# Will this change to a Trainium2 kernel pass its check?

The kernel runs 3 model parts in a row (sana, mpt1b, qwenmoe) on the 8 cores of one Trainium2 chip. It is written with Tile and Bass and kept as a source tree under src/, which a build step joins into one file. The check builds it, runs it in the instruction-level simulator with the race detector on, and compares the outputs with a reference. The source before the change passes.

## The change

~~~diff
--- a/src/common/consts.py
+++ b/src/common/consts.py
@@ -1,4 +1,5 @@
 import numpy as np
+from src.common import norm
 from src.common.arena import SIDE
 from src.common.kit import BF, F32, P
 from src.common.pe import flip
@@ -12,7 +13,7 @@
     "ident": ("keep", 0, (P, P), BF),
     "ones": ("keep", 256, (P, P), BF),
     "cols": ("keep", 512, (P, 80), F32),
-    "eps": ("keep", 832, (P, 2), F32),
+    "eps": ("keep", 832, (P, 4), F32),
     "vecs": ("keep", 864, (ROWS, P), BF),
     "smask": ("keep", 1120, (P, 132), BF),
 }
@@ -32,6 +33,8 @@
     for i, e in enumerate(EPS):
         last = nc.vector.memset(b["eps"][:, i : i + 1], e)
     last.then_inc(k.sem("const"), 1)
+    nc.vector.memset(b["eps"][:, 2:3], -0.5).then_inc(k.sem("const"), 1)
+    norm.HALF[0] = b["eps"][:, 2:3]
     nc.scalar.wait_ge(k.sem("const"), 1)
     for name, row, length in VECTORS:
         whole, source = length // P, k.ins[name]
--- a/src/common/ln_cols.py
+++ b/src/common/ln_cols.py
@@ -21,7 +21,7 @@
     v, a, mv = k.sem(s.tag + "_v"), k.sem(s.tag + "_a"), b[s.tag + "mv"]
     nc.vector.wait_ge(arrival(k, s.tag, i), 16)
     nc.vector.bn_aggr(mv[:, i, :], b[s.tag + "got"][:, i].rearrange("p r s -> p (r s)")).then_inc(v, 1)
-    nc.scalar.wait_ge(v, i + 1)
+    nc.gpsimd.wait_ge(v, i + 1)
     root, scratch = b[s.tag + "r"][:, i : i + 1], b[s.tag + "tmp"][:, i : i + 1]
     inverse_root(nc, root, scratch, mv[:, i, 1:2], b["eps"][:, 0:1], a, 2 * i)
     nc.vector.wait_ge(a, 2 * i + 2)
--- a/src/common/ln_rows.py
+++ b/src/common/ln_rows.py
@@ -19,7 +19,7 @@
     stats(nc, b[s.tag + "st"][:, i], rows, s.piece).then_inc(v, 1)
     nc.vector.wait_ge(v, 2 * i + 1)
     nc.vector.bn_aggr(mv[:, i, :], b[s.tag + "st"][:, i].rearrange("p c s -> p (c s)")).then_inc(v, 1)
-    nc.scalar.wait_ge(v, 2 * i + 2)
+    nc.gpsimd.wait_ge(v, 2 * i + 2)
     out, scratch = b[s.tag + "r"][:, i : i + 1], b[s.tag + "tmp"][:, i : i + 1]
     inverse_root(nc, out, scratch, mv[:, i, 1:2], b["eps"][:, s.eps : s.eps + 1], a, 2 * i)
 def normalize(k, s, i, rows, out):
--- a/src/common/norm.py
+++ b/src/common/norm.py
@@ -1,10 +1,11 @@
-from src.common.kit import ACT
+from src.common.kit import ACT, ALU
+HALF=[None]
 def stats(nc, out, rows, width):
     for c in range(rows.shape[1] // width):
         last = nc.vector.bn_stats(out[:, c, :], rows[:, c * width : (c + 1) * width])
     return last
 def inverse_root(nc, out, scratch, var, eps, sem, count, scale=1.0):
-    nc.scalar.activation(scratch, var, ACT.Ln, bias=eps, scale=scale).then_inc(sem, 1)
-    nc.scalar.wait_ge(sem, count + 1)
-    nc.scalar.activation(out, scratch, ACT.Exp, scale=-0.5).then_inc(sem, 1)
+    nc.gpsimd.tensor_scalar(scratch, var, eps, None, ALU.add).then_inc(sem, 1)
+    nc.gpsimd.wait_ge(sem, count + 1)
+    nc.gpsimd.tensor_tensor(out, scratch, HALF[0][0:var.shape[0], :], op=ALU.pow).then_inc(sem, 1)
 
--- a/src/qwenmoe/project.py
+++ b/src/qwenmoe/project.py
@@ -19,7 +19,9 @@
     rows = b["m.y1_0"][0:ROWS].rearrange("p r c -> p (r c)")
     nc.scalar.wait_ge(arrival(k, "y1", 0), 16)
     nc.scalar.activation(b["q.z"][:], rows, ACT.Square, accum_out=b["q.ss"][:]).then_inc(a, 1)
-    nc.scalar.wait_ge(a, 1)
+    nc.vector.wait_ge(a, 1)
+    nc.vector.tensor_scalar(b["q.ss"][:], b["q.ss"][:], 1.0 / DIM, None, ALU.mult).then_inc(k.sem("rms_m"), 1)
+    nc.gpsimd.wait_ge(k.sem("rms_m"), 1)
     inverse_root(nc, b["q.root"][:], b["q.ln"][:], b["q.ss"][:], b["eps"][0:ROWS, EPS : EPS + 1], a, 1, scale=1.0 / DIM)
     nc.vector.wait_ge(a, 3)
     nc.vector.tensor_scalar(b["q.z"][:], rows, b["q.root"][:], None, ALU.mult).then_inc(k.sem("rms_z"), 1)
~~~

## Review

The change moves the inverse square root from the scalar engine to gpsimd and adds a constant after a semaphore increment. In src/qwenmoe/project.py, who waits on rms_a, and in what order?

~~~text
$ cat -n src/qwenmoe/project.py | sed -n '1,70p'
1	from src.common.exchange import arrival
2	from src.common.kit import ACT, ALU, BF, P
3	from src.common.norm import inverse_root
4	from src.common.pe import chain, flip
5	from src.common.stream import filled
6	from src.qwenmoe.config import ANGLE_PARTS, BIAS_PARTS, CHUNKS, COLS, DIM, EPS, G_A, QK, RMS, ROWS, TOKENS, V
7	def load(k):
8	    nc, b, i = k.nc, k.buf, k.ins
9	    for j, name in enumerate("qkv"):
10	        source = i[f"qwenmoe_b_{name}"][:].unsqueeze(0)
11	        nc.scalar.dma_start(out=b["q.brow"][0:1, COLS * j : COLS * (j + 1)], in_=source).then_inc(k.sem("q.brow"), 16)
12	    for name in ("cos", "sin"):
13	        source = i["qwenmoe_" + name][:, :].to_broadcast([TOKENS, 64])
14	        nc.scalar.dma_start(out=b["q." + name][:], in_=source).then_inc(k.sem("q.angles"), 16)
15	    nc.sync.wait_ge(k.sem("red_v"), 2)
16	    nc.sync.dma_start(out=b["q.res"][:], in_=b["m.ys"][1:ROWS:2, 0, :]).then_inc(k.sem("q.res"), 16)
17	def norm(k):
18	    nc, b, a = k.nc, k.buf, k.sem("rms_a")
19	    rows = b["m.y1_0"][0:ROWS].rearrange("p r c -> p (r c)")
20	    nc.scalar.wait_ge(arrival(k, "y1", 0), 16)
21	    nc.scalar.activation(b["q.z"][:], rows, ACT.Square, accum_out=b["q.ss"][:]).then_inc(a, 1)
22	    nc.scalar.wait_ge(a, 1)
23	    inverse_root(nc, b["q.root"][:], b["q.ln"][:], b["q.ss"][:], b["eps"][0:ROWS, EPS : EPS + 1], a, 1, scale=1.0 / DIM)
24	    nc.vector.wait_ge(a, 3)
25	    nc.vector.tensor_scalar(b["q.z"][:], rows, b["q.root"][:], None, ALU.mult).then_inc(k.sem("rms_z"), 1)
26	    bank = k.bank[4 + RMS % 3][:].bitcast(BF)
27	    nc.tensor.wait_ge(k.sem("rms_z"), 1)
28	    nc.tensor.wait_ge(k.free[4 + RMS % 3], RMS // 3)
29	    blocks = [b["q.z"][:, P * c : P * (c + 1)] for c in range(CHUNKS)]
30	    flip(nc, bank, blocks, b["ident"], pitch=ROWS).then_inc(k.full[4 + RMS % 3], 1)
31	    nc.vector.wait_ge(k.full[4 + RMS % 3], RMS // 3 + 1)
32	    gain = b["cols"][:, G_A : G_A + CHUNKS].unsqueeze(2).to_broadcast([P, CHUNKS, ROWS])
33	    turned = bank[:, 0 : CHUNKS * ROWS].rearrange("p (c t) -> p c t", c=CHUNKS)
34	    nc.vector.tensor_tensor(b["q.h"][:], turned, gain, op=ALU.mult).then_inc(k.free[4 + RMS % 3], 1)
35	def project(k):
36	    nc, b = k.nc, k.buf
37	    nc.tensor.wait_ge(k.free[4 + RMS % 3], RMS // 3 + 1)
38	    nc.tensor.wait_ge(k.sem("q.brow"), 16 * BIAS_PARTS)
39	    for n, names in ((QK, "qk"), (V, "v")):
40	        nc.tensor.wait_ge(k.free[n % 4], n // 4)
41	        for g, name in enumerate(names):
42	            nc.tensor.wait_ge(filled(k, "q.w" + name), 16)
43	            pairs = [(b["q.h"][:, c, 1:ROWS:2], b["q.w" + name][:, c, :]) for c in range(CHUNKS)]
44	            at = COLS * "qkv".index(name)
45	            pairs.append((b["ones"][0:1, 0:TOKENS], b["q.brow"][0:1, at : at + COLS]))
46	            last = chain(nc, k.bank[n % 4][0:TOKENS, COLS * g : COLS * (g + 1)], pairs)
47	        last.then_inc(k.full[n % 4], 1)
48	    nc.vector.wait_ge(k.full[QK % 4], QK // 4 + 1)
49	    flat = b["q.qk"][:].rearrange("t g s e -> t (g s e)")
50	    nc.vector.tensor_copy(flat, k.bank[QK % 4][0:TOKENS, :]).then_inc(k.free[QK % 4], 1)
51	    nc.scalar.wait_ge(k.full[V % 4], V // 4 + 1)
52	    nc.scalar.copy(b["q.v"][:], k.bank[V % 4][0:TOKENS, 0:COLS]).then_inc(k.free[V % 4], 1)
53	def rotate(k):
54	    nc, b, v = k.nc, k.buf, k.sem("rot_v")
55	    eight = lambda x: b[x][:].rearrange("t g s e -> t (g s) e")
56	    nc.vector.wait_ge(k.sem("q.angles"), 16 * ANGLE_PARTS)
57	    nc.vector.wait_ge(k.free[QK % 4], QK // 4 + 1)
58	    for out, angle in (("q.c", "q.cos"), ("q.s", "q.sin")):
59	        nc.vector.tensor_tensor(eight(out), eight("q.qk"), b[angle][:].unsqueeze(1).to_broadcast([TOKENS, 8, 64]), op=ALU.mult).then_inc(v, 1)
60	    nc.vector.wait_ge(v, 2)
61	    c, s, rot = b["q.c"], b["q.s"], b["q.rot"]
62	    nc.vector.tensor_tensor(rot[:, :, 0, :], c[:, :, 0, :], s[:, :, 1, :], op=ALU.subtract).then_inc(v, 1)
63	    nc.vector.tensor_tensor(rot[:, :, 1, :], c[:, :, 1, :], s[:, :, 0, :], op=ALU.add).then_inc(v, 1)
64	    nc.vector.wait_ge(v, 4)
65	    nc.vector.tensor_copy(b["q.qb"][:], rot[:, 0:2].rearrange("t g s e -> t (g s e)")).then_inc(v, 1)
~~~

The use of inverse_root in src/qwenmoe/project.py is line 23. How do the column norms order the mv, tmp and r tiles in src/common/ln_cols.py, and which gpsimd instructions stand around the moved ones?

~~~text
$ cat -n src/common/ln_cols.py | sed -n '1,60p'
1	from dataclasses import dataclass
2	from src.common.exchange import arrival, gather_rows
3	from src.common.kit import ACT, ALU
4	from src.common.norm import inverse_root, stats
5	from src.common.outbox import turn_out
6	@dataclass(frozen=True)
7	class ColumnNorm:
8	    tag: str
9	    cols: int
10	    first: int
11	    blocks: tuple
12	    gain: int
13	    bias: int | None
14	def share(k, s, i, x):
15	    nc, b, sem = k.nc, k.buf, k.sem(s.tag + "_s")
16	    stats(nc, b[s.tag + "st"][:, i], x, s.cols).then_inc(sem, 1)
17	    nc.gpsimd.wait_ge(sem, i + 1)
18	    gather_rows(k, b[s.tag + "got"][:, i], b[s.tag + "st"][:, i, 0, :], arrival(k, s.tag, i))
19	def normalize(k, s, i, x, z):
20	    nc, b = k.nc, k.buf
21	    v, a, mv = k.sem(s.tag + "_v"), k.sem(s.tag + "_a"), b[s.tag + "mv"]
22	    nc.vector.wait_ge(arrival(k, s.tag, i), 16)
23	    nc.vector.bn_aggr(mv[:, i, :], b[s.tag + "got"][:, i].rearrange("p r s -> p (r s)")).then_inc(v, 1)
24	    nc.scalar.wait_ge(v, i + 1)
25	    root, scratch = b[s.tag + "r"][:, i : i + 1], b[s.tag + "tmp"][:, i : i + 1]
26	    inverse_root(nc, root, scratch, mv[:, i, 1:2], b["eps"][:, 0:1], a, 2 * i)
27	    nc.vector.wait_ge(a, 2 * i + 2)
28	    if i >= 2:
29	        m = s.first + i - 2
30	        nc.vector.wait_ge(k.full[4 + m % 3], m // 3 + 1)
31	    half = z[:, i % 2, 0 : s.cols]
32	    nc.vector.tensor_scalar(half, x, mv[:, i, 0:1], root, ALU.subtract, ALU.mult).then_inc(k.sem(s.tag + "_z"), 1)
33	def turn(k, s, i, z, outs):
34	    nc, b = k.nc, k.buf
35	    m = s.first + i
36	    nc.tensor.wait_ge(k.sem(s.tag + "_z"), i + 1)
37	    bank = turn_out(k, m, z[:, i % 2, :], s.blocks)
38	    nc.scalar.wait_ge(k.full[4 + m % 3], m // 3 + 1)
39	    for g, w in enumerate(s.blocks):
40	        gain = b["cols"][0:w, s.gain + g : s.gain + g + 1]
41	        bias = 0.0 if s.bias is None else b["cols"][0:w, s.bias + g : s.bias + g + 1]
42	        last = nc.scalar.activation(outs[g], bank[0:w, 128 * g : 128 * g + 128], ACT.Identity, bias=bias, scale=gain)
43	    last.then_inc(k.free[4 + m % 3], 1)
44	    nc.gpsimd.wait_ge(k.free[4 + m % 3], m // 3 + 1)
~~~

How do the row norms in src/common/ln_rows.py order the mv, tmp and r tiles, and which engine reads r and after which wait?

~~~text
$ cat -n src/common/ln_rows.py | sed -n '1,60p'
1	from dataclasses import dataclass
2	from src.common.kit import ACT, ALU, BF, P
3	from src.common.norm import inverse_root, stats
4	from src.common.pe import flip
5	@dataclass(frozen=True)
6	class RowNorm:
7	    tag: str
8	    piece: int
9	    eps: int
10	    first: int
11	    groups: tuple
12	    width: int
13	    gain: int
14	    bias: int | None
15	def measure(k, s, i, rows):
16	    nc, b = k.nc, k.buf
17	    v, a = k.sem(s.tag + "_v"), k.sem(s.tag + "_a")
18	    mv = b[s.tag + "mv"]
19	    stats(nc, b[s.tag + "st"][:, i], rows, s.piece).then_inc(v, 1)
20	    nc.vector.wait_ge(v, 2 * i + 1)
21	    nc.vector.bn_aggr(mv[:, i, :], b[s.tag + "st"][:, i].rearrange("p c s -> p (c s)")).then_inc(v, 1)
22	    nc.scalar.wait_ge(v, 2 * i + 2)
23	    out, scratch = b[s.tag + "r"][:, i : i + 1], b[s.tag + "tmp"][:, i : i + 1]
24	    inverse_root(nc, out, scratch, mv[:, i, 1:2], b["eps"][:, s.eps : s.eps + 1], a, 2 * i)
25	def normalize(k, s, i, rows, out):
26	    nc, b = k.nc, k.buf
27	    nc.vector.wait_ge(k.sem(s.tag + "_a"), 2 * i + 2)
28	    mean, root = b[s.tag + "mv"][:, i, 0:1], b[s.tag + "r"][:, i : i + 1]
29	    nc.vector.tensor_scalar(out, rows, mean, root, ALU.subtract, ALU.mult).then_inc(k.sem(s.tag + "_z"), 1)
30	def turn(k, s, i, rows, h):
31	    nc, b = k.nc, k.buf
32	    nc.tensor.wait_ge(k.sem(s.tag + "_z"), i + 1)
33	    for g, chunks in enumerate(s.groups):
34	        m = s.first + 3 * i + g
35	        bank = k.bank[4 + m % 3][:].bitcast(BF)
36	        if m >= 3:
37	            nc.tensor.wait_ge(k.free[4 + m % 3], m // 3)
38	        blocks = [rows[:, P * c : min(P * (c + 1), s.width)] for c in chunks]
39	        flip(nc, bank, blocks, b["ident"]).then_inc(k.full[4 + m % 3], 1)
40	        engine = nc.vector if g else nc.scalar
41	        engine.wait_ge(k.full[4 + m % 3], m // 3 + 1)
42	        for j, c in enumerate(chunks):
43	            w = blocks[j].shape[1]
44	            out, source = h[0:w, c, :], bank[0:w, P * j : P * (j + 1)]
45	            gain = b["cols"][0:w, s.gain + c : s.gain + c + 1]
46	            bias = None if s.bias is None else b["cols"][0:w, s.bias + c : s.bias + c + 1]
47	            if not g:
48	                last = nc.scalar.activation(out, source, ACT.Identity, bias=0.0 if bias is None else bias, scale=gain)
49	            elif bias is None:
50	                last = nc.vector.tensor_scalar(out, source, gain, None, ALU.mult)
51	            else:
52	                last = nc.vector.tensor_scalar(out, source, gain, bias, ALU.mult, ALU.add)
53	        last.then_inc(k.free[4 + m % 3], 1)
54	def wait_turned(k, s, i):
55	    for g in range(3):
56	        m = s.first + 3 * i + g
57	        k.nc.tensor.wait_ge(k.free[4 + m % 3], m // 3 + 1)
~~~

The lines show these hazards: gpsimd order and cycles, the new semaphore rms_m, pow on gpsimd, and reads of the new half column. Which gpsimd instructions and waits does src/ hold, and where, as neighbours of the moved ones?

~~~text
$ grep -rnE gpsimd src
src/mpt1b/down.py:27:        nc.gpsimd.wait_ge(k.free[n % 4], n // 4 + 1)
src/mpt1b/down.py:29:        nc.gpsimd.wait_ge(k.sem("m.credit"), 16)
src/mpt1b/down.py:40:        nc.gpsimd.wait_ge(v, 1)
src/mpt1b/down.py:42:    nc.gpsimd.wait_ge(v, 2 * i + 2)
src/mpt1b/attend.py:60:        nc.gpsimd.wait_ge(k.free[n % 4], n // 4 + 1)
src/qwenmoe/attend.py:90:    nc.gpsimd.wait_ge(k.free[4 + m % 3], m // 3 + 1)
src/qwenmoe/out.py:17:    nc.gpsimd.wait_ge(k.free[n % 4], n // 4 + 1)
src/qwenmoe/out.py:19:    nc.gpsimd.wait_ge(arrival(k, "y2", 0), 16)
src/qwenmoe/keys.py:10:    k.nc.gpsimd.dma_start(out=k.buf["q.delta"][:].rearrange("p b m -> p (b m)"), in_=source).then_inc(k.sem("delta"), 16)
src/sana/down.py:13:    nc.gpsimd.wait_ge(k.free[n % 4], n // 4 + 1)
src/sana/mix.py:37:    nc.gpsimd.wait_ge(k.free[4 + m % 3], m // 3 + 1)
src/sana/up.py:27:    nc.gpsimd.wait_ge(k.free[4 + m % 3], m // 3 + 1)
src/schedule.py:93:    k.nc.gpsimd.wait_ge(k.sem("door"), 16)
src/schedule.py:157:        k.nc.gpsimd.wait_ge(k.free[4 + m % 3], m // 3 + 1)
src/schedule.py:159:        k.nc.gpsimd.wait_ge(exchange.arrival(k, "y0", t), 16)
src/schedule.py:160:    k.nc.gpsimd.wait_ge(k.sem("sent"), 16 * (SANA_SENDS + MPT_SENDS))
src/schedule.py:197:        k.nc.gpsimd.wait_ge(exchange.arrival(k, "y1", i), 16)
src/schedule.py:203:    k.nc.gpsimd.wait_ge(exchange.arrival(k, "y1", 2), 16)
src/schedule.py:204:    k.nc.gpsimd.wait_ge(k.sem("sent"), 16 * (SANA_SENDS + MPT_SENDS + TAIL_SENDS + 2))
src/common/section.py:15:        k.nc.gpsimd.nop().then_inc(end, 1)
src/common/consts.py:28:    nc.gpsimd.dma_start(out=b["ident"][:], in_=k.table["eye"][:, :]).then_inc(k.sem("ident"), 16)
src/common/consts.py:29:    nc.gpsimd.dma_start(out=b["smask"][:], in_=k.table["smask"][:, :]).then_inc(k.sem("smask"), 16)
src/common/exchange.py:7:    k.nc.gpsimd.remote_sem_update_broadcast(k.sem("door"), k.sem("sent"), bir_kernel_barrier=GROUP)
src/common/exchange.py:9:    return k.nc.gpsimd.remote_dma_broadcast_einops(dst, src, remote_sem=sem, local_sem=k.sem("sent"), **pattern)
src/common/exchange.py:17:    k.nc.gpsimd.remote_sem_update_broadcast(k.sem(name), k.sem("sent"))
src/common/ln_cols.py:17:    nc.gpsimd.wait_ge(sem, i + 1)
src/common/ln_cols.py:44:    nc.gpsimd.wait_ge(k.free[4 + m % 3], m // 3 + 1)
~~~

How does lib/ restrict the pow operation, by engine or by kind of instruction?

~~~text
$ grep -rnE '\bpow\b|\.pow\b' lib/concourse
(library or docs, not printed)
~~~

The moved work joins gpsimd waits in src/schedule.py. In which order does src/schedule.py emit stages?

~~~text
$ cat -n src/schedule.py | sed -n '1,75p'
1	from contextlib import ExitStack
2	from src.common import acts, consts, exchange, stream
3	from src.common.arena import open_arena, place
4	from src.common.kit import Kit, P
5	from src.common.section import section
6	from src.mpt1b import alibi, attend, qkv
7	from src.mpt1b import config as mpt
8	from src.mpt1b import down as m_down
9	from src.mpt1b import ln_in as m_ln_in
10	from src.mpt1b import ln_mid as m_ln_mid
11	from src.mpt1b import out as m_out
12	from src.mpt1b import plan as m_plan
13	from src.mpt1b import up as m_up
14	from src.qwenmoe import attend as q_attend
15	from src.qwenmoe import keys
16	from src.qwenmoe import out as q_out
17	from src.qwenmoe import plan as q_plan
18	from src.qwenmoe import project as q_project
19	from src.sana import down, ln_in, ln_mid, mix, out, plan, project, state, up
20	SANA_SENDS = 1 + 4 * 8
21	MPT_SENDS = 3 * 3
22	TAIL_SENDS = 3 * 2 + 1
23	def store_rows(k, out, t, name):
24	    k.nc.sync.dma_start(out=k.outs[out][t * P : (t + 1) * P, :], in_=name.rearrange("p r c -> p (r c)"))
25	def run(tc, ins, outs):
26	    with ExitStack() as stack:
27	        k = Kit(tc, ins, outs)
28	        open_arena(stack, k)
29	        consts.tables(k)
30	        alibi.table(k)
31	        keys.table(k)
32	        for buffers in (consts.BUFFERS, plan.BUFFERS, m_plan.BUFFERS, m_plan.MLP_BUFFERS, q_plan.EARLY_BUFFERS, q_plan.BUFFERS):
33	            place(k, buffers)
34	        first = plan.loads(k)
35	        m_first, m_ups, m_downs = m_plan.loads(k)
36	        q_keys, q_first, q_last = q_plan.loads(k)
37	        stream.place_loads(k, [*first, *m_first, *q_keys, *m_ups, *m_downs, *q_first, *q_last])
38	        with section(k, "rows"):
39	            sana_loads(k, [*first, *m_first])
40	            sana(k)
41	            for i in range(3):
42	                m_ln_in.keep_residual(k, i)
43	            stream.issue(k, [*q_keys, *m_ups, *m_downs[0:2]])
44	            mpt_attention(k)
45	            m_up.wait_input(k, k.nc.sync)
46	            stream.issue(k, [*m_downs[2:4], *q_first])
47	        with section(k, "mlp"):
48	            mpt_mlp(k)
49	        for t in range(4):
50	            store_rows(k, 0, t, k.buf["y0"][:, t])
51	        with section(k, "tokens"):
52	            qwen_scores(k, q_last)
53	        for i in range(2):
54	            store_rows(k, 1, i, k.buf[f"m.y1_{i}"])
55	        with section(k, "decode"):
56	            qwen_mix(k)
57	        store_rows(k, 1, 2, k.buf["m.y1_2"])
58	        k.nc.sync.dma_start(out=outs[2][:, :], in_=k.buf["q.y2"][:].rearrange("t r c -> t (r c)"))
59	def sana_loads(k, loads):
60	    exchange.open_doors(k)
61	    ln_in.load(k, 0)
62	    ln_in.load(k, 1)
63	    k.core = k.nc.sync.partition_id()
64	    k.head0 = plan.first_column(k.nc.sync, k.core)
65	    stream.issue(k, loads[0:2])
66	    project.load_head_rows(k)
67	    ln_in.load(k, 2)
68	    ln_in.load(k, 3)
69	    stream.issue(k, loads[2:3])
70	    out.load(k)
71	    stream.issue(k, loads[3:])
72	    consts.load(k)
73	    project.load_column_rows(k)
74	    alibi.load(k)
75	    keys.load(k)
~~~

consts.load, which sets HALF, is called at src/schedule.py line 72. Which stages stand before and after the gpsimd door wait at line 93?

~~~text
$ cat -n src/schedule.py | sed -n '76,150p'
76	def sana(k):
77	    acts.use(k, acts.LOG_EXP)
78	    state.clear(k)
79	    ln_mid.clear(k)
80	    up.clear(k)
81	    ln_in.measure(k, 0)
82	    ln_in.normalize(k, 0)
83	    ln_in.measure(k, 1)
84	    consts.turn_vectors(k)
85	    ln_in.turn(k, 0)
86	    for t in range(4):
87	        if t < 3:
88	            ln_in.normalize(k, t + 1)
89	            ln_in.turn(k, t + 1)
90	        if t < 2:
91	            ln_in.measure(k, t + 2)
92	        project.keys_values(k, t)
93	    k.nc.gpsimd.wait_ge(k.sem("door"), 16)
94	    project.query(k, 0)
95	    state.gather(k)
96	    project.query(k, 1)
97	    project.turn_query(k, 0)
98	    mix.attend(k, 0)
99	    project.query(k, 2)
100	    mix.turn(k, 0)
101	    project.turn_query(k, 1)
102	    mix.attend(k, 1)
103	    project.query(k, 3)
104	    mix.turn(k, 1)
105	    project.turn_query(k, 2)
106	    mix.attend(k, 2)
107	    project.turn_query(k, 3)
108	    mix.turn(k, 2)
109	    mix.attend(k, 3)
110	    mix.turn(k, 3)
111	    alibi.make(k)
112	    for t in range(3):
113	        out.step(k, t)
114	    ln_mid.normalize(k, 0)
115	    ln_mid.turn(k, 0)
116	    out.step(k, 3)
117	    for t in range(1, 4):
118	        ln_mid.normalize(k, t)
119	        ln_mid.turn(k, t)
120	    acts.use(k, acts.GELU)
121	    for t in range(4):
122	        up.step(k, t)
123	        if t:
124	            up.turn(k, t - 1)
125	    up.turn(k, 3)
126	    acts.use(k, acts.LOG_EXP)
127	    for i in range(4):
128	        down.step(k, i)
129	def mpt_attention(k):
130	    m_ln_in.measure(k, 0)
131	    m_ln_in.normalize(k, 0)
132	    m_ln_in.turn(k, 0)
133	    for i in range(3):
134	        if i < 2:
135	            m_ln_in.measure(k, i + 1)
136	            m_ln_in.normalize(k, i + 1)
137	            m_ln_in.turn(k, i + 1)
138	        qkv.step(k, i)
139	        if i:
140	            attend.score(k, i - 1)
141	        if i == 2:
142	            attend.mix(k, 0)
143	        qkv.turn(k, i)
144	    attend.mix(k, 1)
145	    attend.score(k, 2)
146	    m_out.step(k, 0)
147	    attend.mix(k, 2)
148	    m_out.step(k, 1)
149	    m_out.step(k, 2)
150	    for i in range(3):
~~~

HALF is set at src/schedule.py line 72, ahead of measure at line 81. Where does the qwenmoe norm stand relative to the gpsimd waits for y1 at lines 197 and 203?

~~~text
$ cat -n src/schedule.py | sed -n '151,225p'
151	        m_ln_mid.normalize(k, i)
152	        m_ln_mid.turn(k, i)
153	    for g in range(8):
154	        keys.turn(k, g)
155	    for g in range(5, 8):
156	        m = 46 + g
157	        k.nc.gpsimd.wait_ge(k.free[4 + m % 3], m // 3 + 1)
158	    for t in range(4):
159	        k.nc.gpsimd.wait_ge(exchange.arrival(k, "y0", t), 16)
160	    k.nc.gpsimd.wait_ge(k.sem("sent"), 16 * (SANA_SENDS + MPT_SENDS))
161	def mpt_mlp(k):
162	    acts.use(k, acts.GELU)
163	    for i in range(2):
164	        for g in range(2):
165	            m_up.step(k, i, g)
166	        if i:
167	            m_down.reduce(k, 0)
168	        for g in range(2):
169	            m_up.turn(k, i, g)
170	        m_down.step(k, i, 0)
171	        m_down.step(k, i, 1)
172	        if i:
173	            acts.use(k, acts.LOG_EXP)
174	            q_project.load(k)
175	            q_project.norm(k)
176	        m_down.step(k, i, 2)
177	        m_down.step(k, i, 3)
178	        m_down.scatter(k, i)
179	def qwen_scores(k, loads):
180	    q_project.project(k)
181	    q_project.rotate(k)
182	    acts.use(k, acts.GELU)
183	    m_up.step(k, 2, 0)
184	    q_attend.score(k)
185	    m_down.reduce(k, 1)
186	    m_up.step(k, 2, 1)
187	    stream.issue(k, loads)
188	    q_attend.top(k)
189	    m_up.turn(k, 2, 0)
190	    m_up.turn(k, 2, 1)
191	    acts.use(k, acts.LOG_EXP)
192	    q_attend.soften(k)
193	    for c in range(4):
194	        m_down.step(k, 2, c)
195	    m_down.scatter(k, 2)
196	    for i in range(2):
197	        k.nc.gpsimd.wait_ge(exchange.arrival(k, "y1", i), 16)
198	def qwen_mix(k):
199	    q_attend.mix(k)
200	    m_down.reduce(k, 2)
201	    q_attend.send(k)
202	    q_out.step(k)
203	    k.nc.gpsimd.wait_ge(exchange.arrival(k, "y1", 2), 16)
204	    k.nc.gpsimd.wait_ge(k.sem("sent"), 16 * (SANA_SENDS + MPT_SENDS + TAIL_SENDS + 2))
~~~

The pow search pointed to lib/concourse/numerics/gpsimd.py lines 2 and 55 to 99. Is pow on gpsimd tensor_tensor supported in the simulator, and for which number types?

~~~text
$ cat -n lib/concourse/numerics/gpsimd.py | sed -n '50,112p'
(library or docs, not printed)
~~~

The pow notes allow it on gpsimd tensor_tensor, float32 operands. How does src/mpt1b/down.py order credit, send and the reduce on gpsimd, ahead of and behind the qwenmoe norm?

~~~text
$ cat -n src/mpt1b/down.py | sed -n '1,60p'
1	from src.common.exchange import arrival, gather_rows, return_credit, scatter_columns
2	from src.common.kit import ALU, AX
3	from src.common.pe import chain
4	from src.common.stream import filled
5	from src.mpt1b.config import DOWN, F_UP
6	def step(k, i, c):
7	    nc, b, n = k.nc, k.buf, DOWN[i][c]
8	    cols = slice(512 * c, 512 * (c + 1))
9	    if i == 0 and c == 0:
10	        for j in range(4):
11	            nc.tensor.wait_ge(filled(k, f"m.down{j}"), 16)
12	    nc.tensor.wait_ge(k.free[n % 4], n // 4)
13	    for g in range(2):
14	        m = F_UP[i] + g
15	        nc.tensor.wait_ge(k.free[4 + m % 3], m // 3 + 1)
16	        pairs = [(b["m.hidT"][:, i, r, :], b[f"m.down{r // 2}"][:, r % 2, cols]) for r in range(4 * g, 4 * g + 4)]
17	        last = chain(nc, k.bank[n % 4][:, :], pairs, first=g == 0, close=g == 1)
18	    last.then_inc(k.full[n % 4], 1)
19	    out = b["m.part"][:, i, cols]
20	    engine = nc.vector if c % 2 else nc.scalar
21	    copy = nc.vector.tensor_copy if c % 2 else nc.scalar.copy
22	    engine.wait_ge(k.full[n % 4], n // 4 + 1)
23	    copy(out, k.bank[n % 4][:, :]).then_inc(k.free[n % 4], 1)
24	def scatter(k, i):
25	    nc, b = k.nc, k.buf
26	    for n in DOWN[i]:
27	        nc.gpsimd.wait_ge(k.free[n % 4], n // 4 + 1)
28	    if i == 2:
29	        nc.gpsimd.wait_ge(k.sem("m.credit"), 16)
30	    scatter_columns(k, b["m.got"][:, i % 2], b["m.part"][:, i, :], arrival(k, "mpart", i))
31	def reduce(k, i):
32	    nc, b, v = k.nc, k.buf, k.sem("red_v")
33	    x1 = b["m.x1"][:, i, :]
34	    nc.vector.wait_ge(arrival(k, "mpart", i), 16)
35	    total = b["m.total"][:, i % 2, :]
36	    nc.vector.tensor_reduce(total, b["m.got"][:, i % 2].rearrange("p r f -> p f r"), AX.X, ALU.add).then_inc(v, 1)
37	    nc.vector.wait_ge(v, 2 * i + 1)
38	    nc.vector.tensor_tensor(b["m.ys"][:, i, :], total, x1, op=ALU.add).then_inc(v, 1)
39	    if i == 0:
40	        nc.gpsimd.wait_ge(v, 1)
41	        return_credit(k, "m.credit")
42	    nc.gpsimd.wait_ge(v, 2 * i + 2)
43	    gather_rows(k, b[f"m.y1_{i}"][:], b["m.ys"][:, i, :], arrival(k, "y1", i))
~~~

Does src/sana/out.py place the share of each tile ahead of the normalize that waits for it?

~~~text
$ grep -rnE 'share\(|\.v\b|def step|wait_ge' src/sana/out.py
11:def step(k, t):
14:    nc.tensor.wait_ge(arrival(k, "mix", t), 32)
16:    nc.vector.wait_ge(k.sem("xres"), 16)
17:    nc.vector.wait_ge(k.full[n % 4], n // 4 + 1)
19:    nc.vector.wait_ge(k.free[n % 4], n // 4 + 1)
20:    ln_mid.share(k, t)
~~~

src/sana/out.py line 20 shares in each step. Where in src/mpt1b/out.py do share and the waits stand?

~~~text
$ grep -rnE 'share\(|def step|wait_ge|gpsimd|scalar' src/mpt1b/out.py
7:def step(k, i):
10:    nc.tensor.wait_ge(filled(k, "m.wo"), 16)
11:    nc.tensor.wait_ge(arrival(k, "mmix", i), 16)
12:    nc.tensor.wait_ge(k.free[n % 4], n // 4)
15:    nc.vector.wait_ge(k.sem(f"m.res{i}"), 16)
16:    nc.vector.wait_ge(k.full[n % 4], n // 4 + 1)
18:    nc.vector.wait_ge(k.free[n % 4], n // 4 + 1)
19:    ln_mid.share(k, i)
~~~

The shares stand in m_out.step, line 19 of src/mpt1b/out.py, ahead of the normalize calls at schedule.py line 151. Open points are the library's limits on other gpsimd operations and on semaphores. Does the changed kernel pass the check?

## Verdict

1. The change moves the inverse root from scalar Ln/Exp to gpsimd add/pow; qwenmoe scales q.ss on vector first.
2. Values: (var+eps)^-0.5, with q.ss times 1/DIM first, equals the old formula; the numerics notes allow float32 pow on gpsimd.
3. Bytes: eps becomes 832+4*4=848, below vecs at 864. HALF is set in consts.load (schedule.py 72), before measure (81). Its memset precedes bn_aggr on vector, and gpsimd waits for that increment.
4. q.ss: scalar Square, rms_a 1, vector scale, rms_m, gpsimd, rms_a 2 and 3, vector. Each wait follows one chain, so no other increment can meet it.
5. Scalar loses its waits on v: turn waits on full, which follows z on vector.
6. The heaviest risk is gpsimd blocking its sends. Normalize 0 of mid needs share 0, issued in out.step 0; share 3 comes after, without need from it. The mmid shares precede normalize.
7. The qwenmoe norm needs y1_0, sent in reduce 0 before it; scatter 1 comes later. No cycle is seen.
8. Open: library limits on other gpsimd operations and on semaphores, not read; likely harmless.

Forecast: passes.

## The check

~~~text
tile_stack_sana_mpt1b_qwenmoe.py: 41 modules, 1496 lines
Relative error of output 0 in the simulator: 2.831e-03
Relative error of output 1 in the simulator: 4.247e-03
Relative error of output 2 in the simulator: 5.176e-03
1 passed
~~~

## What the pass rests on

The changed kernel passed, with relative errors 2.831e-03, 4.247e-03 and 5.176e-03. The wait on rms_m in src/qwenmoe/project.py is the new link there from vector to gpsimd. With it taken away, does the check stop at gpsimd's read of q.ss, and by which of its checks?

The gpsimd wait for rms_m holds the add on gpsimd until scalar has written q.ss from the arrived m.y1_0 and vector has scaled it. Ahead of it on gpsimd stand reduce(0)'s waits on red_v and the send of y1_0, which do not cover q.ss. Without the wait, gpsimd likely reads q.ss before scalar's Square, while its bytes (b 13952) were last written through m.mixT (b 4608 to 16896), and its increments of rms_a could also meet vector's wait at 1.

~~~diff
--- a/src/qwenmoe/project.py
+++ b/src/qwenmoe/project.py
@@ -21,7 +21,6 @@
     nc.scalar.activation(b["q.z"][:], rows, ACT.Square, accum_out=b["q.ss"][:]).then_inc(a, 1)
     nc.vector.wait_ge(a, 1)
     nc.vector.tensor_scalar(b["q.ss"][:], b["q.ss"][:], 1.0 / DIM, None, ALU.mult).then_inc(k.sem("rms_m"), 1)
-    nc.gpsimd.wait_ge(k.sem("rms_m"), 1)
     inverse_root(nc, b["q.root"][:], b["q.ln"][:], b["q.ss"][:], b["eps"][0:ROWS, EPS : EPS + 1], a, 1, scale=1.0 / DIM)
     nc.vector.wait_ge(a, 3)
     nc.vector.tensor_scalar(b["q.z"][:], rows, b["q.root"][:], None, ALU.mult).then_inc(k.sem("rms_z"), 1)
~~~

Bad read: the run should stop at the gpsimd tensor_scalar of inverse_root reading q.ss, likely reported as uninitialized or potentially conflicting with m.mixT. Less likely is a RaceCondition on q.ss or a SemaphoreRace on rms_a.

~~~text
tile_stack_sana_mpt1b_qwenmoe.py: 41 modules, 1495 lines
E   concourse.bass_interp.WorkerFailure: Worker process crashed during simulation: 4 (exit code 1), 5 (exit code 1), 6 (exit code 1), 7 (exit code 1), 8 (exit code 1)
E   Worker 4 raised RuntimeError: Attempt to read data for sbuf tensor timed_kernel/q.ss_189 (id: 102) accessed memory that's potentially conflicting with
E     - timed_kernel/m.mixT_136 (debug: Some(OpDebugInfo(OpDebugInfoData { op_name: None, tensorizer_id: None, filename: Some("tile_stack_sana_mpt1b_qwenmoe.py"), lineno: Some(73), bass_funcname: Some("common_arena__place"), kernel_name: Some("test_tile_stack_sana_mpt1b_qwenmoe:timed_kernel"), 
E    [len(self.mem_ids) = 144]
E   caused by RuntimeError: in instruction I-2467: OpDebugInfo(OpDebugInfoData { op_name: None, tensorizer_id: None, filename: Some("tile_stack_sana_mpt1b_qwenmoe.py"), lineno: Some(377), bass_funcname: Some("common_norm__inverse_root"), kernel_name: Some("test_tile_stack_sana_mpt1b_qwenmoe:timed_kernel"), 
E   (The other workers' errors are in this exception's `raised`, and on stderr.)
1 failed
~~~

## Why

In the changed src/qwenmoe/project.py, scalar writes q.ss by Square and increments rms_a, vector waits for 1, scales q.ss in place and increments rms_m, and gpsimd waits for rms_m before inverse_root reads q.ss. That version passed. With the rms_m wait alone removed, the run failed in common_norm__inverse_root: worker 4's read of q.ss met bytes potentially conflicting with m.mixT. The runs do not isolate the gpsimd waits on v in src/common/ln_rows.py and src/common/ln_cols.py, or the order of the -0.5 memset. In the source before the change and in the version that passed, the engine running inverse_root first waited for the increment of the instruction that last wrote its variance input; the version without that wait for q.ss failed.

Read before the verdict: src/qwenmoe/project.py:1-70, src/common/ln_cols.py:1-60, src/common/ln_rows.py:1-60, src/schedule.py:1-75, src/schedule.py:76-150, src/schedule.py:151-225, lib/concourse/numerics/gpsimd.py:50-112, src/mpt1b/down.py:1-60.
